# Will this change to a Trainium2 kernel pass its check?

The kernel runs 3 model parts in a row (bertb, ebf, cerebras) on the 8 cores of one Trainium2 chip. It is written with Tile and Bass and kept as a source tree under src/, which a build step joins into one file. The check builds it, runs it in the instruction-level simulator with the race detector on, and compares the outputs with a reference. The source before the change passes.

## The change

~~~diff
--- a/src/bertb/attend_order.py
+++ b/src/bertb/attend_order.py
@@ -1,7 +1,6 @@
 from src.bertb import attend, project
 from src.bertb.attend import CHUNKS, N_KEY
 from src.bertb.config import SEG0, T
-from src.common import tables
 PIECES = [(c, u, piece) for c in range(len(CHUNKS)) for u in range(len(attend.units(c))) for piece in range(3)]
 EARLY = 18
 VALUES = [(c, i) for c in range(3) for i in range(project.CHUNKS[c][1] // 128)]
@@ -26,7 +25,6 @@
     nc.tensor.wait_ge(s.act, n.act)
     nc.tensor.wait_ge(s.dve, n.dve)
     nc.tensor.wait_ge(s.pool, 12)
-    tables.load(k, tables.LOG_EXP)
     nc.scalar.wait_ge(s.pe, n.pe)
     nc.vector.wait_ge(s.pe, n.pe)
     for edge in (slice(SEG0 - 4, SEG0), slice(T, T + 8)):
--- a/src/bertb/load.py
+++ b/src/bertb/load.py
@@ -2,13 +2,13 @@
 from src.bertb.config import D, SEG0, SEGS, WIN
 from src.bertb.plan import B_DOWN, B_O, PE_OUT
 def first(k):
-    load(k, k.nc.sync, 0, ("x0", "wk"))
-    load(k, k.nc.scalar, 1, ("x1", "wk", "wq", "x3", "wv"))
+    load(k, k.nc.sync, 0, ("x1", "wk"))
+    load(k, k.nc.scalar, 1, ("x0", "wk", "wq", "x2", "wv"))
     k.nc.sync.wait_ge(k.s.dve, 1)
     for i, name in enumerate("kqv"):
         b = bass.AP(k.ins[f"bertb_b_{name}"], 0, [[192, 1], [1, 192]])
         k.nc.sync.dma_start(out=k.t["rows0"][0:1, 192 * i : 192 * i + 192], in_=b).then_inc(k.s.first["row"], 16)
-    load(k, k.nc.sync, 0, ("wq", "x2", "x4", "wv"))
+    load(k, k.nc.sync, 0, ("wq", "x3", "x4", "wv"))
 def load(k, engine, half, names):
     tiles = k.ins["bertb_x"][:, :].rearrange("(t p) d -> p t d", p=128)
     for name in names:
--- a/src/bertb/plan.py
+++ b/src/bertb/plan.py
@@ -21,6 +21,7 @@
         ("gm_bm", [120, 2, D], BF16, 70208),
         ("pm", [128, 12], F32, 73280),
         ("nm", [128, 16], BF16, 73344),
+        ("bkq", [128, 3], F32, 73376),
         ("y0a", [128, 384], BF16, 73568),
         ("y0b", [120, D], BF16, 75104),
     ]
@@ -41,7 +42,7 @@
         ("tmp1", [120, D], F32, 29952),
     ]
     return A.table(arena, A.WORK, A.END, first + over_xs + ffn)
-PE_PROJECT, PE_ATTEND, PE_VEC, PE_OUT, PE_NORM, PE_UP, PE_DOWN, PE_END = 1, 17, 20, 23, 25, 29, 53, 58
+PE_PROJECT, PE_ATTEND, PE_VEC, PE_OUT, PE_NORM, PE_UP, PE_DOWN, PE_END = 1, 18, 21, 24, 26, 30, 54, 59
 ATT = {"sc": 48, "mx": 48, "nm": 16, "rw": 16, "rc": 5, "st": 50, "ex": 50, "av": 50, "mv": 5}
 B_KQV, B_O, B_DOWN = 0, 576, 1344
 def units(ins):
--- a/src/bertb/project.py
+++ b/src/bertb/project.py
@@ -1,10 +1,12 @@
 from concourse import bass
 from src.bertb.config import HALF, HEAD, SEG0, T
 from src.bertb.plan import B_KQV, PE_ATTEND
-from src.common.mm import accumulate
-from src.common.types import ACT, ALU
+from src.common import tables
+from src.common.mm import accumulate, warm
+from src.common.tally import Tally
+from src.common.types import ACT, ALU, U32
 CHUNKS = ((0, 512), (512, 512), (1024, 256))
-SELECT = 8
+ON_ACT = (1, 3, 5, 7)
 def frames(k, n):
     nc, s, t = k.nc, k.s, k.t
     nc.gpsimd.wait_ge(s.pool, n.pool)
@@ -17,67 +19,79 @@
     for name in ("ka", "kb"):
         nc.gpsimd.memset(t[name][64:65, :], 1.0).then_inc(s.pool, 1)
     return n._replace(pool=n.pool + 8)
-def select(k, n):
-    nc, s, par = k.nc, k.s, k.t["par"]
-    rows = k.t["rows0"][0:1, B_KQV : B_KQV + 576].rearrange("p (i c) -> p i c", i=3)
-    nc.vector.wait_ge(s.first["row"], 48)
-    nc.vector.wait_ge(s.dve, n.dve)
-    for i, (w, p) in enumerate([(rows, 1)] + [(k.t["wkqv"][:, i], 128) for i in range(3)]):
-        if i:
-            nc.vector.wait_ge(s.first["w" + "kqv"[i - 1]], 32)
-        nc.vector.tensor_scalar(w[:, :, 0:64], w[:, :, 0:64], par[0:p, 1:2], None, ALU.mult).then_inc(s.dve, 1)
-        nc.vector.wait_ge(s.dve, n.dve + 2 * i + 1)
-        nc.vector.scalar_tensor_tensor(w[:, :, 0:64], w[:, :, 128:192], par[0:p, 0:1], w[:, :, 0:64], ALU.mult, ALU.add).then_inc(s.dve, 1)
-def transposes(k, n, lo, hi):
-    nc, s, t = k.nc, k.s, k.t
-    for i in range(lo, hi):
-        bank = i % 4
-        nc.tensor.wait_ge(s.first[f"x{i // 2}"], 16)
-        if i >= 4:
-            nc.tensor.wait_ge(s.act if i % 2 else s.dve, (n.act if i % 2 else n.dve) + evacs(i - 4))
-        for c in range(6):
-            op = nc.tensor.transpose(k.arena.bank16(bank, 128, 128, 128 * c), t["xs"][:, i, 128 * c : 128 * c + 128], t["ident"][:])
-        op.then_inc(s.pe, 1)
-        src = k.arena.bank16(bank, 128, 768).rearrange("p (c q) -> p c q", c=6)
-        dst = t["xT"][:, :, 128 * i : 128 * i + 128]
-        pe = n.pe + i + 2 * (i // 4) + 1
-        if i % 2:
-            nc.scalar.wait_ge(s.pe, pe)
-            nc.scalar.copy(dst, src).then_inc(s.act, 1)
-        else:
-            nc.vector.wait_ge(s.pe, pe)
-            nc.vector.tensor_copy(dst, src).then_inc(s.dve, 1)
-def evacs(i):
-    return i // 2 + 1 + 2 * (i // 4) + (SELECT if i % 2 == 0 and i >= 4 else 0)
-def chunk(k, n, c):
-    nc, s, t = k.nc, k.s, k.t
+def emit(k, n):
+    y = Tally(k, n)
+    tables.load(k, tables.LOG_EXP)
+    warm(k, 6, 5)
+    k.nc.tensor.wait_ge(k.s.pool, 4)
+    tiles = {}
+    for i in range(4):
+        tile(k, y, tiles, i)
+    heads = {"row": select(k, y, k.t["rows0"][0:1, B_KQV : B_KQV + 576].rearrange("p (i c) -> p i c", i=3), ("row", 48))}
+    heads["k"] = select(k, y, k.t["wkqv"][:, 0], ("wk", 32))
+    biases(k, y, heads["row"])
+    heads["q"] = select(k, y, k.t["wkqv"][:, 1], ("wq", 32))
+    chunk(k, y, tiles, 0, 0, heads["k"])
+    chunk(k, y, tiles, 0, 1, heads["q"])
+    for i in range(4, 10):
+        tile(k, y, tiles, i)
+    chunk(k, y, tiles, 1, 0)
+    select(k, y, k.t["wkqv"][:, 2], ("wv", 32))
+    chunk(k, y, tiles, 1, 1)
+    chunk(k, y, tiles, 2, 0)
+    chunk(k, y, tiles, 2, 1)
+    assert y.n.pe == PE_ATTEND
+    return y.n
+def select(k, y, w, arrived):
+    rows, i, _ = w.shape
+    k.nc.vector.wait_ge(k.s.first[arrived[0]], arrived[1])
+    mask = k.t["par"][0:rows, 0:1].bitcast(U32).unsqueeze(1).broadcast_to([rows, i, 64])
+    y.wait(k.nc.vector, ("dve", y.n.dve))
+    return y.up("dve", k.nc.vector.copy_predicated(w[:, :, 0:64], mask, w[:, :, 128:192]))
+def biases(k, y, row):
+    nc, t = k.nc, k.t
+    y.wait(nc.tensor, row)
+    for j in range(2):
+        op = nc.tensor.matmul(
+            k.arena.bank(7, 128, 1, j), t["rows0"][:, B_KQV + 192 * j : B_KQV + 192 * j + 128], t["ones"][:, 0:1], start=True, stop=True
+        )
+    y.wait(nc.vector, y.up("pe", op))
+    y.up("dve", nc.vector.tensor_copy(t["bkq"][:, 0:2], k.arena.bank(7, 128, 2)))
+    y.up("dve", nc.vector.tensor_scalar(t["bkq"][:, 2:3], k.arena.bank(7, 128, 1, 1), 0.125, None, ALU.mult))
+def tile(k, y, tiles, i):
+    nc, t = k.nc, k.t
+    bank = i % 4
+    nc.tensor.wait_ge(k.s.first[f"x{i // 2}"], 16)
+    if i >= 4:
+        y.wait(nc.tensor, tiles[i - 4])
+    for c in range(6):
+        op = nc.tensor.transpose(k.arena.bank16(bank, 128, 128, 128 * c), t["xs"][:, i, 128 * c : 128 * c + 128], t["ident"][:])
+    there = y.up("pe", op)
+    src = k.arena.bank16(bank, 128, 768).rearrange("p (c q) -> p c q", c=6)
+    dst = t["xT"][:, :, 128 * i : 128 * i + 128]
+    if i in ON_ACT:
+        y.wait(nc.scalar, there)
+        tiles[i] = y.up("act", nc.scalar.copy(dst, src))
+    else:
+        y.wait(nc.vector, there)
+        tiles[i] = y.up("dve", nc.vector.tensor_copy(dst, src))
+def chunk(k, y, tiles, c, j, weights=None):
+    nc, t = k.nc, k.t
     lo, size = CHUNKS[c]
-    done = min(4 * c + 4, 10)
-    for j in range(2):
-        g = 2 * c + j
-        if c == 0:
-            nc.tensor.wait_ge(s.dve, n.dve + 2 + 4 + 2 * j)
-        if j == 0:
-            nc.tensor.wait_ge(s.act, n.act + done // 2 + g)
-            nc.tensor.wait_ge(s.dve, n.dve + done // 2 + g + (SELECT if c else 0))
-        ps = k.arena.bank(4 + g % 4, 128, size)
-        accumulate(nc, ps, [(t["wkqv"][:, j, i, 0:128], t["xT"][:, i, lo : lo + size]) for i in range(6)], stop=False)
-        bias = t["rows0"][:, B_KQV + 192 * j : B_KQV + 192 * j + 128]
-        accumulate(nc, ps, [(bias, t["ones"][:, 0:size])], start=False).then_inc(s.pe, 1)
-        nc.vector.wait_ge(s.pe, n.pe + done + g + 1)
-        nc.scalar.wait_ge(s.pe, n.pe + done + g + 1)
-        a, b = (t["ka"], t["kb"]) if j == 0 else (t["qa"], t["qbn"])
-        scale = 0.125 if j else 1.0
-        nc.vector.tensor_scalar(a[0:64, lo : lo + size], ps[0:64], scale, None, ALU.mult).then_inc(s.dve, 1)
-        nc.scalar.activation(out=b[0:64, lo : lo + size], in_=ps[64:128], func=ACT.Copy, scale=scale).then_inc(s.act, 1)
-def emit(k, n):
-    k.nc.tensor.wait_ge(k.s.pool, 4)
-    for c in range(3):
-        transposes(k, n, 4 * c, min(4 * c + 4, 10))
-        if c == 0:
-            select(k, n._replace(dve=n.dve + 2))
-        chunk(k, n, c)
-    return n._replace(pe=n.pe + 16, act=n.act + 11, dve=n.dve + 11 + SELECT)
+    g = 2 * c + j
+    y.wait(nc.tensor, *[tiles[i] for i in range(lo // 128, (lo + size) // 128)], *([weights] if weights else []))
+    if g >= 4:
+        y.wait(nc.tensor, *tiles["out"][g - 4])
+    ps = k.arena.bank(4 + g % 4, 128, size)
+    there = y.up("pe", accumulate(nc, ps, [(t["wkqv"][:, j, i, 0:128], t["xT"][:, i, lo : lo + size]) for i in range(6)]))
+    y.wait(nc.vector, there)
+    y.wait(nc.scalar, there)
+    bias, a, b = t["bkq"], (t["ka"], t["qa"])[j][0:64, lo : lo + size], (t["kb"], t["qbn"])[j][0:64, lo : lo + size]
+    second = (0.125, ALU.mult) if j else (None, ALU.bypass)
+    out = [y.up("dve", nc.vector.tensor_scalar(a, ps[0:64], bias[0:64, j : j + 1], second[0], ALU.add, second[1]))]
+    scale = 0.125 if j else 1.0
+    out.append(y.up("act", nc.scalar.activation(out=b, in_=ps[64:128], func=ACT.Identity, bias=bias[64:128, 2 * j : 2 * j + 1], scale=scale)))
+    tiles.setdefault("out", []).append(out)
 def values(k, n, c, i):
     nc, s, t = k.nc, k.s, k.t
     lo, size = CHUNKS[c]
--- /dev/null
+++ b/src/common/tally.py
@@ -0,0 +1,16 @@
+class Tally:
+    def __init__(self, k, n):
+        self.s, self.n = k.s, n
+    def up(self, name, op):
+        self.n = self.n._replace(**{name: getattr(self.n, name) + 1})
+        op.then_inc(getattr(self.s, name), 1)
+        return name, getattr(self.n, name)
+    def wait(self, engine, *marks):
+        last = {}
+        for name, count in marks:
+            last[name] = max(count, last.get(name, 0))
+        for name, count in last.items():
+            engine.wait_ge(getattr(self.s, name), count)
+    def sem(self, mark):
+        return getattr(self.s, mark[0]), mark[1]
+
~~~

## Review

The diff rewrites the emit of src/bertb/project.py around a Tally class and adds a tile bkq. From the diff's hunk on that file, this read asks what the old code counted and waited for.

~~~text
$ cat -n src/bertb/project.py | sed -n '1,80p'
1	from concourse import bass
2	from src.bertb.config import HALF, HEAD, SEG0, T
3	from src.bertb.plan import B_KQV, PE_ATTEND
4	from src.common.mm import accumulate
5	from src.common.types import ACT, ALU
6	CHUNKS = ((0, 512), (512, 512), (1024, 256))
7	SELECT = 8
8	def frames(k, n):
9	    nc, s, t = k.nc, k.s, k.t
10	    nc.gpsimd.wait_ge(s.pool, n.pool)
11	    for name in ("qa", "ka", "kb", "qb"):
12	        nc.gpsimd.memset(t[name][64:128, :], 0.0).then_inc(s.pool, 1)
13	    nc.gpsimd.wait_ge(s.pool, n.pool + 4)
14	    for head in range(2):
15	        nc.gpsimd.memset(t["vab"][:, :, head, HEAD:], 1.0).then_inc(s.pool, 1)
16	    nc.gpsimd.wait_ge(s.pool, n.pool + 6)
17	    for name in ("ka", "kb"):
18	        nc.gpsimd.memset(t[name][64:65, :], 1.0).then_inc(s.pool, 1)
19	    return n._replace(pool=n.pool + 8)
20	def select(k, n):
21	    nc, s, par = k.nc, k.s, k.t["par"]
22	    rows = k.t["rows0"][0:1, B_KQV : B_KQV + 576].rearrange("p (i c) -> p i c", i=3)
23	    nc.vector.wait_ge(s.first["row"], 48)
24	    nc.vector.wait_ge(s.dve, n.dve)
25	    for i, (w, p) in enumerate([(rows, 1)] + [(k.t["wkqv"][:, i], 128) for i in range(3)]):
26	        if i:
27	            nc.vector.wait_ge(s.first["w" + "kqv"[i - 1]], 32)
28	        nc.vector.tensor_scalar(w[:, :, 0:64], w[:, :, 0:64], par[0:p, 1:2], None, ALU.mult).then_inc(s.dve, 1)
29	        nc.vector.wait_ge(s.dve, n.dve + 2 * i + 1)
30	        nc.vector.scalar_tensor_tensor(w[:, :, 0:64], w[:, :, 128:192], par[0:p, 0:1], w[:, :, 0:64], ALU.mult, ALU.add).then_inc(s.dve, 1)
31	def transposes(k, n, lo, hi):
32	    nc, s, t = k.nc, k.s, k.t
33	    for i in range(lo, hi):
34	        bank = i % 4
35	        nc.tensor.wait_ge(s.first[f"x{i // 2}"], 16)
36	        if i >= 4:
37	            nc.tensor.wait_ge(s.act if i % 2 else s.dve, (n.act if i % 2 else n.dve) + evacs(i - 4))
38	        for c in range(6):
39	            op = nc.tensor.transpose(k.arena.bank16(bank, 128, 128, 128 * c), t["xs"][:, i, 128 * c : 128 * c + 128], t["ident"][:])
40	        op.then_inc(s.pe, 1)
41	        src = k.arena.bank16(bank, 128, 768).rearrange("p (c q) -> p c q", c=6)
42	        dst = t["xT"][:, :, 128 * i : 128 * i + 128]
43	        pe = n.pe + i + 2 * (i // 4) + 1
44	        if i % 2:
45	            nc.scalar.wait_ge(s.pe, pe)
46	            nc.scalar.copy(dst, src).then_inc(s.act, 1)
47	        else:
48	            nc.vector.wait_ge(s.pe, pe)
49	            nc.vector.tensor_copy(dst, src).then_inc(s.dve, 1)
50	def evacs(i):
51	    return i // 2 + 1 + 2 * (i // 4) + (SELECT if i % 2 == 0 and i >= 4 else 0)
52	def chunk(k, n, c):
53	    nc, s, t = k.nc, k.s, k.t
54	    lo, size = CHUNKS[c]
55	    done = min(4 * c + 4, 10)
56	    for j in range(2):
57	        g = 2 * c + j
58	        if c == 0:
59	            nc.tensor.wait_ge(s.dve, n.dve + 2 + 4 + 2 * j)
60	        if j == 0:
61	            nc.tensor.wait_ge(s.act, n.act + done // 2 + g)
62	            nc.tensor.wait_ge(s.dve, n.dve + done // 2 + g + (SELECT if c else 0))
63	        ps = k.arena.bank(4 + g % 4, 128, size)
64	        accumulate(nc, ps, [(t["wkqv"][:, j, i, 0:128], t["xT"][:, i, lo : lo + size]) for i in range(6)], stop=False)
65	        bias = t["rows0"][:, B_KQV + 192 * j : B_KQV + 192 * j + 128]
66	        accumulate(nc, ps, [(bias, t["ones"][:, 0:size])], start=False).then_inc(s.pe, 1)
67	        nc.vector.wait_ge(s.pe, n.pe + done + g + 1)
68	        nc.scalar.wait_ge(s.pe, n.pe + done + g + 1)
69	        a, b = (t["ka"], t["kb"]) if j == 0 else (t["qa"], t["qbn"])
70	        scale = 0.125 if j else 1.0
71	        nc.vector.tensor_scalar(a[0:64, lo : lo + size], ps[0:64], scale, None, ALU.mult).then_inc(s.dve, 1)
72	        nc.scalar.activation(out=b[0:64, lo : lo + size], in_=ps[64:128], func=ACT.Copy, scale=scale).then_inc(s.act, 1)
73	def emit(k, n):
74	    k.nc.tensor.wait_ge(k.s.pool, 4)
75	    for c in range(3):
76	        transposes(k, n, 4 * c, min(4 * c + 4, 10))
77	        if c == 0:
78	            select(k, n._replace(dve=n.dve + 2))
79	        chunk(k, n, c)
80	    return n._replace(pe=n.pe + 16, act=n.act + 11, dve=n.dve + 11 + SELECT)
~~~

The old emit counted 16 PE, 11 ACT and 19 DVE increments and took bias from rows0 by matmul. Following the diff's hunk on src/bertb/plan.py, this read asks which bytes surround bkq at 73376 and which tiles live there.

~~~text
$ cat -n src/bertb/plan.py | sed -n '1,75p'
1	from concourse import bass
2	from src.bertb.config import D, HALF, LOC, T, WIDE
3	from src.common import arena as A
4	from src.common.stream import Unit, by_chunks
5	from src.common.types import BF16, F32
6	PAD = T + 8
7	def tensors(arena):
8	    first = [
9	        ("xs", [128, 10, D], BF16, 0),
10	        ("xT", [128, 6, PAD], BF16, 15360),
11	        ("wkqv", [128, 3, 6, 192], BF16, 30816),
12	        ("ka", [128, T], BF16, 42336),
13	        ("kb", [128, T], BF16, 44896),
14	        ("qa", [128, T], BF16, 47456),
15	        ("qbn", [64, PAD], BF16, 50016),
16	        ("qb", [128, 8 * HALF], BF16, 52608),
17	        ("vab", [128, 10, 2, 128], BF16, 54080),
18	        ("recv", [128, 8, WIDE], BF16, 59200),
19	        ("rows0", [128, 2112], BF16, 62272),
20	        ("own", [120, 2, D], BF16, 67136),
21	        ("gm_bm", [120, 2, D], BF16, 70208),
22	        ("pm", [128, 12], F32, 73280),
23	        ("nm", [128, 16], BF16, 73344),
24	        ("y0a", [128, 384], BF16, 73568),
25	        ("y0b", [120, D], BF16, 75104),
26	    ]
27	    over_xs = [
28	        ("pt", [128, 4, 512], BF16, 0),
29	        ("mixa", [64, PAD], BF16, 4096),
30	        ("send", [128, 8, LOC], BF16, 6688),
31	        ("rinv", [64, 512], F32, 9632),
32	        ("kept", [64, 2, 480], F32, 11680),
33	    ]
34	    ffn = [
35	        ("zhat0", [128, 384], BF16, 15392),
36	        ("zhat1", [120, D], BF16, 16896),
37	        ("x1T", [128, 6, WIDE], BF16, 18432),
38	        ("hidT", [128, 24, WIDE], BF16, 20736),
39	        ("tmp0", [128, 384], F32, 15392),
40	        ("gm_bm0", [128, 2, 384], BF16, 33024),
41	        ("tmp1", [120, D], F32, 29952),
42	    ]
43	    return A.table(arena, A.WORK, A.END, first + over_xs + ffn)
44	PE_PROJECT, PE_ATTEND, PE_VEC, PE_OUT, PE_NORM, PE_UP, PE_DOWN, PE_END = 1, 17, 20, 23, 25, 29, 53, 58
45	ATT = {"sc": 48, "mx": 48, "nm": 16, "rw": 16, "rc": 5, "st": 50, "ex": 50, "av": 50, "mv": 5}
46	B_KQV, B_O, B_DOWN = 0, 576, 1344
47	def units(ins):
48	    wo, up, down = ins["bertb_w_o"], ins["bertb_w_up"], ins["bertb_w_down"]
49	    lo, hi = slice(0, 64), slice(64, 128)
50	    out = []
51	    for h in range(2):
52	        a = bass.AP(wo, 128 * h * D, [[D, 64], [192 * D, 4], [1, D]])
53	        b = bass.AP(wo, 64 * D, [[D, 64], [192 * D, 4], [1, D]])
54	        out.append(Unit(f"bertb_wo{h}", [128, 4, D], [(lo, a), (hi, b)], PE_NORM))
55	    for b in range(4):
56	        src = up[:, 768 * b : 768 * b + 768].rearrange("(k p) n -> p k n", p=128)
57	        out.append(Unit(f"bertb_up{b}", [128, 6, 768], by_chunks(src, 3), PE_UP + 6 * b + 6))
58	    for b in range(4):
59	        src = down[768 * b : 768 * b + 768, :].rearrange("(k p) n -> p k n", p=128)
60	        out.append(Unit(f"bertb_down{b}", [128, 6, D], by_chunks(src, 3), PE_DOWN + b + 2))
61	    return out
~~~

bkq starts where nm ends (73344 plus 16 entries of 2 bytes is 73376) and its 12 bytes end at 73388, below y0a at 73568, so this table has room. Following warm, tables.load, par, ident and PE_ATTEND from the diff, this search asks where each is defined or used in src.

~~~text
$ grep -rnE '\bwarm\(|tables\.load|"par"|"ident"|PE_ATTEND|PE_PROJECT|"ones"|LOG_EXP|project\.|load\.first' src
src/ebf/norm_in.py:9:    norm.stats(nc, s, n.dve, n.pool, halves(x), t["stat"], LOC, 16, EPS, t["par"], shift=False)
src/ebf/norm_in.py:11:    warm(k, 5, 8)
src/ebf/norm_in.py:13:    transpose.to_psum(nc, s, k.arena, t["xhat"], t["ident"], LOC, (0, 1))
src/ebf/hand.py:13:    norm.stats(nc, s, n.dve, n.pool, halves(x), t["stat"], m, 0, EPS, t["par"], shift=False)
src/ebf/hand.py:21:        op = nc.tensor.transpose(k.arena.bank16(0, 128, m, m * c), t["xhat3"][:, 128 * c : 128 * c + 128], t["ident"][0:m, 0:m])
src/ebf/hand.py:23:    warm(k, 2, 7)
src/ebf/mlp.py:11:    norm.stats(nc, s, n.dve, n.pool, x, t["stat"], OWN, 0, EPS, t["par"], shift=False)
src/ebf/mlp.py:19:    transpose.to_psum(nc, s, k.arena, t["xhat2"], t["ident"], OWN, (0, 1))
src/ebf/mlp.py:46:        accumulate(nc, ps, [(t["ident"][0:OWN, :], t["x2"][:, part])], stop=False)
src/ebf/mlp.py:47:        accumulate(nc, ps, [(t["ones"][:, 0:128], t["rows1"][:, B_DOWN + 384 * b : B_DOWN + 384 * b + 384])], start=False, stop=False)
src/ebf/project.py:47:    accumulate(nc, ps, [(t["ones"][:, 0:128], t["rows1"][:, B_V + 384 * b : B_V + 384 * b + 384])], stop=False)
src/ebf/merge.py:14:        op = nc.tensor.transpose(k.arena.bank16(c // 3, 128, LOC, LOC * (c % 3)), t["mixn"][0:LOC, 128 * c : 128 * c + 128], t["ident"][0:LOC, 0:LOC])
src/ebf/merge.py:41:        nc.vector.tensor_scalar(t["pairT"][:, :, edge], t["pairT"][:, :, edge], t["par"][:, side : side + 1], None, ALU.mult).then_inc(s.dve, 1)
src/ebf/merge.py:51:        accumulate(nc, ps, [(t["ones"][:, 0:128], t["rows1"][:, B_MERGE + 384 * b : B_MERGE + 384 * b + 384])], start=False, stop=False)
src/ebf/merge.py:65:    tables.load(k, tables.SILU)
src/ebf/gate.py:32:    ones = k.t["ones"][:, 0:128]
src/ebf/gate.py:48:    accumulate(nc, var, [(t["sq"][:, c, :], t["ones"][:, 0:1]) for c in range(12)]).then_inc(s.pe, 1)
src/ebf/gate.py:52:    nc.gpsimd.tensor_tensor(t["var_g"][:, 1:2], t["var_g"][:, 0:1], t["par"][0:LOC, 4:5], ALU.pow).then_inc(s.pool, 1)
src/ebf/gate.py:54:    nc.vector.tensor_scalar(t["diag_g"][:], t["ident"][0:LOC, 0:LOC], t["var_g"][:, 1:2], None, ALU.mult).then_inc(s.dve, 1)
src/ebf/gate.py:75:        nc.vector.tensor_scalar(t["uT"][:, :, edge], t["uT"][:, :, edge], t["par"][:, side : side + 1], None, ALU.mult).then_inc(s.dve, 1)
src/ebf/plan.py:12:PE_ATTEND = PE_SCALE + 1
src/ebf/plan.py:13:PE_PROJECT = PE_ATTEND + 6
src/ebf/plan.py:14:PE_MERGE = PE_PROJECT + 9
src/ebf/plan.py:70:        return Unit(f"ebf_bias{b}", [LOC, 6, D], parts[0:2], PE_ATTEND + 2 + 4 * b, parts[2])
src/ebf/plan.py:80:        out.append(Unit(f"ebf_out{b}", [128, 6, D], by_chunks(rows("out", D * b, D * b + D), 3), PE_PROJECT + 3))
src/ebf/taps.py:20:    k.nc.gpsimd.tensor_copy(k.t["sel"][:, 0:OWN].rearrange("p (g q) -> p g q", g=3), own(k.t["ident"][0:LOC, 0:LOC])).then_inc(k.s.pool, 1)
src/ebf/taps.py:36:        eye = t["ident"][:].unsqueeze(1).broadcast_to(shape)
src/ebf/attend.py:43:        op = nc.tensor.transpose(k.arena.bank16(4 + h % 2, 128, 128, 128 * g), t["prob"][:, h % 2, 128 * g : 128 * g + 128], t["ident"][:])
src/ebf/attend.py:68:    tables.load(k, tables.LOG_EXP)
src/schedule.py:50:    load.first(k)
src/schedule.py:62:    n = project.frames(k, n)
src/schedule.py:63:    n = project.emit(k, n)
src/schedule.py:64:    n = project.half_of_b(k, n)
src/schedule.py:74:    n = vec.transpose(nc, s, n, k.arena, t["vec_rows"], t["ident"], t["vec"], 4)
src/schedule.py:76:    stream.load(nc, s, [u for u in k.u.values() if 0 < u.after <= ebf_plan.PE_PROJECT])
src/schedule.py:90:    n = ebf_project.keys_values(k, n)
src/schedule.py:91:    ebf_project.send(k, n)
src/schedule.py:96:    n = ebf_project.queries(k, n)
src/schedule.py:106:    stream.load(k.nc, k.s, [u for u in k.u.values() if u.after > ebf_plan.PE_PROJECT])
src/schedule.py:132:    n = cer_project.emit(k, n)
(101 lines in all)
~~~

The search named src/schedule.py 50 to 132 for load.first, frames, emit, half_of_b and the later PE_PROJECT loads; par and ones were not shown being filled. Reading on from there, this asks what runs before emit and what follows it.

~~~text
$ cat -n src/schedule.py | sed -n '1,80p'
1	from contextlib import ExitStack
2	from src.bertb import attend_order, ffn, load, mix, norms, output, project
3	from src.bertb import plan as bertb_plan
4	from src.cerebras import attend as cer_attend
5	from src.cerebras import fold
6	from src.cerebras import load as cer_load
7	from src.cerebras import mlp as cer_mlp
8	from src.cerebras import out as cer_out
9	from src.cerebras import output as cer_output
10	from src.cerebras import plan as cer_plan
11	from src.cerebras import project as cer_project
12	from src.common import arena as A
13	from src.common import consts, exchange, sems, stream, vec
14	from src.common.kernel import Kernel
15	from src.common.types import BF16, Counts
16	from src.ebf import attend as ebf_attend
17	from src.ebf import gate, hand, merge, mlp, norm_in, taps
18	from src.ebf import load as ebf_load
19	from src.ebf import output as ebf_output
20	from src.ebf import plan as ebf_plan
21	from src.ebf import project as ebf_project
22	def run(tc, ins, outs):
23	    nc = tc.nc
24	    with ExitStack() as stack:
25	        arena = A.Arena(nc, stack)
26	        t = consts.tensors(arena) | bertb_plan.tensors(arena) | ebf_plan.tensors(arena)
27	        early, late = t | cer_plan.early(arena), cer_plan.tensors(arena)
28	        t = early | late
29	        shapes = {"y0": [1280, 768], "y1": [768, 768], "y1_all": [256, 768], "xpad": [264, 768], "pbpad": [12, ebf_plan.PB]}
30	        dram = {name: nc.dram_tensor(f"{name}_rows", shape, BF16) for name, shape in shapes.items()}
31	        k = Kernel(nc, sems.alloc(tc), t, {}, arena, ins, dram)
32	        d0, d1 = k.s.done
33	        first = [x[:] for x in early.values()] + [arena.psum[:]] + [dram[x][:] for x in ("y1", "y1_all", "xpad", "pbpad")]
34	        with tc.tile_critical(name="bertb_ebf", done={(d0, 1): [dram["y0"][:]], (d0, 2): first}):
35	            first_loads(k)
36	            pid = nc.sync.partition_id()
37	            k.u.update(stream.place(arena, bertb_plan.units(ins) + ebf_plan.units(ins, dram["pbpad"], pid) + cer_plan.units(ins, pid)))
38	            first += [u.tensor[:] for u in k.u.values()]
39	            n = bertb(k, pid)
40	            n = ebf(k, n, pid)
41	        store(nc, tc, pid, [(outs[0][:, :], dram["y0"][:, :])])
42	        last = [x[:] for name, x in late.items() if name != "y2_all0"] + [t[name][:] for name in cer_plan.FROM_BEFORE]
43	        last += [u.tensor[:] for u in k.u.values() if u.name.startswith("cerebras")] + [arena.psum[:], dram["y1_all"][:]]
44	        with tc.tile_critical(name="cerebras", done={(d1, 1): [dram["y1"][:]], (d1, 2): [t["y2_all0"][:]], (d1, 3): last}):
45	            cerebras(k, n, pid)
46	        pairs = [(outs[2][128 * i : 128 * i + 128, :], t[f"y2_all{i}"][:]) for i in range(2)]
47	        store(nc, tc, pid, [(outs[1][:, :], dram["y1"][:, :])] + pairs)
48	def first_loads(k):
49	    consts.load_id(k.nc, k.s, k.t)
50	    load.first(k)
51	def bertb(k, pid):
52	    nc, s, t = k.nc, k.s, k.t
53	    n = consts.emit(nc, s, Counts(), k.arena, t)
54	    early = [u for u in k.u.values() if not u.after]
55	    stream.load(nc, s, early[:6])
56	    load.rows_sync(k)
57	    load.own_sync(k, pid)
58	    stream.load(nc, s, early[6:])
59	    vec.load(nc, s, k.ins, t["vec_rows"])
60	    cer_load.columns(k, pid)
61	    ebf_load.position_bias(k)
62	    n = project.frames(k, n)
63	    n = project.emit(k, n)
64	    n = project.half_of_b(k, n)
65	    n = attend_order.emit(k, n)
66	    n = ffn.pads(k, n)
67	    n = mix.send_segs(k, n)
68	    n = mix.send_rest(k, n)
69	    padded = n.pool
70	    n = ffn.zero_rows(k, n)
71	    load.late_sync(k)
72	    ebf_load.rows(k, n.pool)
73	    ffn.residual(k)
74	    n = vec.transpose(nc, s, n, k.arena, t["vec_rows"], t["ident"], t["vec"], 4)
75	    n = ffn.project(k, n, padded)
76	    stream.load(nc, s, [u for u in k.u.values() if 0 < u.after <= ebf_plan.PE_PROJECT])
77	    projected = n.pe
78	    n = norms.norm_a(k, n)
79	    exchange.grant(k, "kv_free", pe=projected)
80	    normed = n.dve
~~~

Schedule lines 62 to 64 run frames, emit and half_of_b in that order. From par, ones and ident in the diff, this asks which lines of src/common/consts.py fill those tiles.

~~~text
$ grep -rnE 'def |wait_ge|then_inc|par\b|ones|ident|73|WORK' src/common/consts.py
4:def tensors(arena):
8:            ("ident", [128, 128], BF16, 0),
10:            ("ones", [128, 512], BF16, 512),
13:            ("par", [128, 8], F32, 3840),
20:def load_id(nc, s, t):
21:    nc.sync.dma_start(out=t["pid"][0:1], in_=bass.AP(nc.partition_id_tensor, 0, [[1, 1], [1, 1]])).then_inc(s.first["pid"], 16)
22:def emit(nc, s, n, arena, t):
23:    nc.vector.memset(t["rows0"][:], 0.0).then_inc(s.dve, 1)
24:    nc.vector.memset(t["vec_rows"][:], 0.0).then_inc(s.dve, 1)
25:    nc.vector.memset(t["ones"][:], 1.0).then_inc(s.dve, 1)
26:    nc.vector.memset(t["par"][:, 4:5], -0.5).then_inc(s.dve, 1)
27:    nc.gpsimd.memset(t["ident"][:], 0.0).then_inc(s.pool, 1)
28:    nc.gpsimd.memset(t["flip"][:], 0.0).then_inc(s.pool, 1)
29:    nc.gpsimd.wait_ge(s.pool, n.pool + 2)
30:    for name, base, step, width in (("ident", 0, -1, 128), ("flip", -119, 1, 128)):
33:        ).then_inc(s.pool, 1)
34:    par, row, bit = t["par"], t["id_row"], t["bit"]
35:    nc.vector.wait_ge(s.first["pid"], 16)
36:    nc.vector.tensor_copy(row[0:1, 0:1], t["pid"][0:1]).then_inc(s.dve, 1)
37:    nc.vector.tensor_scalar(bit[0:1], t["pid"][0:1], 1, None, ALU.bitwise_and).then_inc(s.dve, 1)
38:    nc.vector.wait_ge(s.dve, n.dve + 6)
39:    nc.vector.tensor_copy(row[0:1, 1:2], bit[0:1]).then_inc(s.dve, 1)
40:    nc.tensor.wait_ge(s.dve, n.dve + 7)
42:    nc.tensor.matmul(index, t["ones"][0:1, 0:128], row[0:1, :], start=True, stop=True).then_inc(s.pe, 1)
43:    nc.vector.wait_ge(s.pe, n.pe + 1)
44:    nc.vector.tensor_copy(par[:, 0:1], index[:, 1:2]).then_inc(s.dve, 1)
45:    nc.vector.tensor_scalar(par[:, 1:2], index[:, 1:2], -1.0, 1.0, ALU.mult, ALU.add).then_inc(s.dve, 1)
46:    nc.vector.tensor_scalar(par[:, 2:3], index[:, 0:1], 0.5, None, ALU.is_gt).then_inc(s.dve, 1)
47:    nc.vector.tensor_scalar(par[:, 3:4], index[:, 0:1], 6.5, None, ALU.is_lt).then_inc(s.dve, 1)
~~~

Consts lines 27 to 33 write ident on Pool with s.pool increments, and lines 22 to 47 fill ones and par on DVE. The new emit puts warm before the s.pool wait, so from that call this read asks what warm reads and writes.

~~~text
$ cat -n src/common/mm.py | sed -n '1,40p'
1	def accumulate(nc, out, pairs, start=True, stop=True, after=None):
2	    for i, (lhsT, rhs) in enumerate(pairs):
3	        op = nc.tensor.matmul(out, lhsT, rhs, start=start and i == 0, stop=stop and i == len(pairs) - 1)
4	        if after and i == 0:
5	            op.wait_op(after[0], after[1], "sem-ge")
6	    return op
7	def warm(k, bank, n):
8	    for _ in range(n):
9	        k.nc.tensor.matmul(k.arena.bank(bank, 128, 512), k.t["ident"][:], k.t["ones"][:], start=True, stop=True)
10	def pair(arena, bank, m):
11	    return arena.bank(bank, m, 1024).rearrange("p (b x) -> p b x", b=2)[:, :, 0:384]
12	def halves(ap):
13	    return ap.rearrange("p (b x) -> p b x", b=2)
14	def cols(vec, first, n):
15	    return [vec[:, first + i : first + i + 1] for i in range(n)]
~~~

Consts was shown in matching lines, without its byte table's remaining entries or its ending. From the same file, this read asks where par, ident and index lie, what s.pool reaches when ident is complete, and what counts emit returns.

~~~text
$ cat -n src/common/consts.py | sed -n '1,60p'
1	from concourse import bass
2	from src.common import arena as A
3	from src.common.types import ALU, BF16, F32, U32
4	def tensors(arena):
5	    return A.table(
6	        arena, A.CONST, A.DIAG,
7	        [
8	            ("ident", [128, 128], BF16, 0),
9	            ("flip", [128, 128], BF16, 256),
10	            ("ones", [128, 512], BF16, 512),
11	            ("vec", [128, 384], F32, 1536),
12	            ("vec_rows", [128, 3, 128], BF16, 3072),
13	            ("par", [128, 8], F32, 3840),
14	            ("pid", [128, 1], U32, 3872),
15	            ("id_row", [128, 2], BF16, 3904),
16	            ("bit", [128, 1], U32, 3936),
17	            ("stat", [128, 32], F32, 3968),
18	        ],
19	    )
20	def load_id(nc, s, t):
21	    nc.sync.dma_start(out=t["pid"][0:1], in_=bass.AP(nc.partition_id_tensor, 0, [[1, 1], [1, 1]])).then_inc(s.first["pid"], 16)
22	def emit(nc, s, n, arena, t):
23	    nc.vector.memset(t["rows0"][:], 0.0).then_inc(s.dve, 1)
24	    nc.vector.memset(t["vec_rows"][:], 0.0).then_inc(s.dve, 1)
25	    nc.vector.memset(t["ones"][:], 1.0).then_inc(s.dve, 1)
26	    nc.vector.memset(t["par"][:, 4:5], -0.5).then_inc(s.dve, 1)
27	    nc.gpsimd.memset(t["ident"][:], 0.0).then_inc(s.pool, 1)
28	    nc.gpsimd.memset(t["flip"][:], 0.0).then_inc(s.pool, 1)
29	    nc.gpsimd.wait_ge(s.pool, n.pool + 2)
30	    for name, base, step, width in (("ident", 0, -1, 128), ("flip", -119, 1, 128)):
31	        nc.gpsimd.affine_select(
32	            out=t[name][:], in_=t[name][:], compare_op=ALU.not_equal, fill=1.0, base=base, pattern=[[step, width]], channel_multiplier=1
33	        ).then_inc(s.pool, 1)
34	    par, row, bit = t["par"], t["id_row"], t["bit"]
35	    nc.vector.wait_ge(s.first["pid"], 16)
36	    nc.vector.tensor_copy(row[0:1, 0:1], t["pid"][0:1]).then_inc(s.dve, 1)
37	    nc.vector.tensor_scalar(bit[0:1], t["pid"][0:1], 1, None, ALU.bitwise_and).then_inc(s.dve, 1)
38	    nc.vector.wait_ge(s.dve, n.dve + 6)
39	    nc.vector.tensor_copy(row[0:1, 1:2], bit[0:1]).then_inc(s.dve, 1)
40	    nc.tensor.wait_ge(s.dve, n.dve + 7)
41	    index = arena.bank(7, 128, 2)
42	    nc.tensor.matmul(index, t["ones"][0:1, 0:128], row[0:1, :], start=True, stop=True).then_inc(s.pe, 1)
43	    nc.vector.wait_ge(s.pe, n.pe + 1)
44	    nc.vector.tensor_copy(par[:, 0:1], index[:, 1:2]).then_inc(s.dve, 1)
45	    nc.vector.tensor_scalar(par[:, 1:2], index[:, 1:2], -1.0, 1.0, ALU.mult, ALU.add).then_inc(s.dve, 1)
46	    nc.vector.tensor_scalar(par[:, 2:3], index[:, 0:1], 0.5, None, ALU.is_gt).then_inc(s.dve, 1)
47	    nc.vector.tensor_scalar(par[:, 3:4], index[:, 0:1], 6.5, None, ALU.is_lt).then_inc(s.dve, 1)
48	    return n._replace(pe=n.pe + 1, pool=n.pool + 4, dve=n.dve + 11)
~~~

Warm reads ident and ones into bank 6 without a wait or increment; the last Tensor wait in consts is s.dve 7 (line 40), while ident's last write is s.pool increment 3 and flip's is 4. Does any other Tensor wait or instruction of src/common stand between schedule lines 53 and 63, in particular in stream, vec or sems?

~~~text
$ grep -rnE 'tensor\.(wait_ge|matmul|transpose|drain)|pe\.wait|all_engine|barrier|for (e|engine) in' src/common
src/common/mm.py:3:        op = nc.tensor.matmul(out, lhsT, rhs, start=start and i == 0, stop=stop and i == len(pairs) - 1)
src/common/mm.py:9:        k.nc.tensor.matmul(k.arena.bank(bank, 128, 512), k.t["ident"][:], k.t["ones"][:], start=True, stop=True)
src/common/transpose.py:4:        op = nc.tensor.transpose(arena.bank16(banks[k // 3], 128, m, m * (k % 3)), x[0:m, 128 * k : 128 * k + 128], ident[0:m, 0:m])
src/common/consts.py:40:    nc.tensor.wait_ge(s.dve, n.dve + 7)
src/common/consts.py:42:    nc.tensor.matmul(index, t["ones"][0:1, 0:128], row[0:1, :], start=True, stop=True).then_inc(s.pe, 1)
src/common/vec.py:27:    nc.tensor.wait_ge(s.first["vec"], 16 * N_DMA)
src/common/vec.py:28:    nc.tensor.wait_ge(s.first["vec2"], 64)
src/common/vec.py:30:        nc.tensor.transpose(arena.bank16(bank, 128, 128, 128 * i), rows[:, i, :], ident[:]).then_inc(s.pe, 1)
~~~

In the bertb package that schedule lines 56 and 57 call, which lines put a wait on the Tensor engine or wait on s.pool, and does any of them run before emit?

~~~text
$ grep -rnE 'tensor\.wait_ge|wait_ge\((k\.)?s\.pool' src/bertb
src/bertb/mix.py:7:    nc.gpsimd.wait_ge(s.pool, n.pool)
src/bertb/mix.py:11:    nc.gpsimd.wait_ge(s.pool, n.pool + 1)
src/bertb/mix.py:18:    nc.gpsimd.wait_ge(s.pool, n.pool + 1)
src/bertb/attend_order.py:26:    nc.tensor.wait_ge(s.act, n.act)
src/bertb/attend_order.py:27:    nc.tensor.wait_ge(s.dve, n.dve)
src/bertb/attend_order.py:28:    nc.tensor.wait_ge(s.pool, 12)
src/bertb/attend_order.py:42:    nc.tensor.wait_ge(s.act, n.act + 3)
src/bertb/attend_order.py:56:                    nc.tensor.wait_ge(s.pool, n.pool)
src/bertb/project.py:10:    nc.gpsimd.wait_ge(s.pool, n.pool)
src/bertb/project.py:13:    nc.gpsimd.wait_ge(s.pool, n.pool + 4)
src/bertb/project.py:16:    nc.gpsimd.wait_ge(s.pool, n.pool + 6)
src/bertb/project.py:35:        nc.tensor.wait_ge(s.first[f"x{i // 2}"], 16)
src/bertb/project.py:37:            nc.tensor.wait_ge(s.act if i % 2 else s.dve, (n.act if i % 2 else n.dve) + evacs(i - 4))
src/bertb/project.py:59:            nc.tensor.wait_ge(s.dve, n.dve + 2 + 4 + 2 * j)
src/bertb/project.py:61:            nc.tensor.wait_ge(s.act, n.act + done // 2 + g)
src/bertb/project.py:62:            nc.tensor.wait_ge(s.dve, n.dve + done // 2 + g + (SELECT if c else 0))
src/bertb/project.py:74:    k.nc.tensor.wait_ge(k.s.pool, 4)
src/bertb/project.py:96:    nc.gpsimd.wait_ge(s.pool, n.pool)
src/bertb/project.py:100:    nc.gpsimd.wait_ge(s.pool, n.pool + 1)
src/bertb/project.py:109:    nc.gpsimd.wait_ge(s.pool, n.pool + 5)
src/bertb/ffn.py:23:    nc.tensor.wait_ge(s.first["own"], 64)
src/bertb/ffn.py:24:    nc.tensor.wait_ge(s.first["rows0"], 32)
src/bertb/ffn.py:25:    nc.tensor.wait_ge(s.att["mx"], ATT["mx"])
src/bertb/ffn.py:37:    nc.tensor.wait_ge(s.pool, pool)
src/bertb/ffn.py:42:            nc.tensor.wait_ge(s.rx[sem], 16)
src/bertb/ffn.py:52:    nc.tensor.wait_ge(s.dve, dve)
src/bertb/ffn.py:53:    nc.tensor.wait_ge(s.act, n.act)
src/bertb/ffn.py:78:                nc.tensor.wait_ge(s.act, n.act + h + 1)
src/bertb/attend.py:37:    nc.tensor.wait_ge(att["nm"], g + 1)
src/bertb/attend.py:39:        nc.tensor.wait_ge(att["mv"], c - 1)
src/bertb/attend.py:51:        nc.tensor.wait_ge(att["rc"], c + 1)
src/bertb/attend.py:87:            nc.vector.wait_ge(s.pool, n.pool + 4)
src/bertb/norms.py:17:    nc.vector.wait_ge(s.pool, n.pool + 2 + shift)
src/bertb/norms.py:31:    nc.tensor.wait_ge(s.dve, n.dve + 4)
src/bertb/norms.py:40:    nc.tensor.wait_ge(s.act, n.act + 4)
src/bertb/norms.py:81:    nc.vector.wait_ge(s.pool, n.pool)
~~~

Following schedule lines 60 and 61, which call cer_load.columns and ebf_load.position_bias before emit: do src/cerebras/load.py lines put anything on the Tensor or Vector engine there?

~~~text
$ grep -rnE '^def |tensor\.|vector\.|wait_ge' src/cerebras/load.py
6:def columns(k, pid):
12:def zero(k, n):
13:    k.nc.gpsimd.wait_ge(k.s.dve, n.dve)
16:def rows(k, n, pid):
18:    nc.sync.wait_ge(k.s.pool, n.pool)
23:def masks(k, n):
26:    nc.gpsimd.wait_ge(s.pool, n.pool + 1)
31:    nc.vector.wait_ge(s.pool, n.pool + 3)
32:    nc.vector.tensor_scalar(mask[:, 2, :], mask[:, 0, :], par[:, 1:2], None, ALU.mult).then_inc(s.dve, 1)
33:    nc.vector.wait_ge(s.dve, n.dve + 1)
34:    nc.vector.scalar_tensor_tensor(mask[:, 2, :], mask[:, 1, :], par[:, 0:1], mask[:, 2, :], ALU.mult, ALU.add).then_inc(s.dve, 1)
36:def residual(k, pid):
37:    k.nc.sync.wait_ge(k.s.rx["seg2"], 16)
~~~

The other call before emit is ebf_load.position_bias, at schedule line 61. This read of src/ebf/load.py asks which engines it uses and whether it holds the Tensor engine for s.pool.

~~~text
$ cat -n src/ebf/load.py | sed -n '1,60p'
1	from concourse import bass
2	from src.ebf.plan import B_DOWN, B_MERGE, B_V, PB
3	def position_bias(k):
4	    nc, s, pad, pb = k.nc, k.s, k.dram["pbpad"], k.ins["ebf_pos_bias"]
5	    for lo, hi, src in ((4, 1539, 0), (0, 4, 0), (1539, PB, 0)):
6	        nc.sync.dma_start(out=pad[:, lo:hi], in_=pb[:, src : src + hi - lo]).then_inc(s.first["pbpad"], 16)
7	    nc.sync.wait_ge(s.first["pbpad"], 48)
8	def rows(k, pool):
9	    nc, s = k.nc, k.s
10	    nc.sync.wait_ge(s.pool, pool)
11	    for col, name in ((B_V, "ebf_b_v"), (B_MERGE, "ebf_b_merge"), (B_DOWN, "ebf_b_mdown")):
12	        nc.sync.dma_start(out=k.t["rows1"][0:1, col : col + 768], in_=bass.AP(k.ins[name], 0, [[768, 1], [1, 768]])).then_inc(s.first["row1"], 16)
~~~

No Tensor or Vector line appeared for cerebras columns, and position_bias is on sync. In the common and bertb lists, no Tensor wait on s.pool stands between consts line 42 and project line 74. The new warm stands before that wait. Stream's placement of units was not read. Does the check report the unordered read of ident?

## Verdict

1. The change puts warm(k, 6, 5) before the Tensor wait for s.pool 4 in the emit of src/bertb/project.py. The matmuls of warm read ident and ones and write bank 6 (mm.py:9).
2. Pool writes ident: a memset (consts.py:27), then affine_select for ident, third of four s.pool increments (lines 30 to 33).
3. Before, project.py:74 held Tensor for s.pool 4 ahead of the first read of ident, the transposes.
4. Now the last Tensor wait before warm is s.dve 7 (consts.py:40). It covers ones (line 25). The DVE lines before it wait for s.first pid and s.dve, not s.pool. The greps over src/common and src/bertb, and the cerebras and ebf load files, show no other such wait.
5. PSUM: bank 6 is next written by chunk g=2 on the same engine. Bank 7's bias columns are read by DVE before tiles 4 and 6 are copied, which g=3 waits for. Closed.
6. Memory: bkq is 73376 to 73388, between nm's end and y0a at 73568. Closed inside that table.
7. Counts: 1 + 10 + 1 + 6 = 18 matches PE_ATTEND.
8. Open and lighter: the copy_predicated mask type, the Identity activation's table, the counts in half_of_b and the input queues.
9. The weightiest risk is step 4: nothing orders the Pool writes of ident with warm's reads, so a data race is likely reported.

Forecast: data race.

## The check

~~~text
tile_stack_bertb_ebf_cerebras.py: 49 modules, 2191 lines
E   concourse.bass_interp.WorkerRaceCondition: Worker process crashed during simulation: 1 (exit code 1), 2 (exit code 1), 3 (exit code 1), 4 (exit code 1), 5 (exit code 1), 6 (exit code 1), 7 (exit code 1), 8 (exit code 1)
E   Worker 1 raised bass_rust.RaceCondition: Single-core race (core 0)
E   READ(timed_kernel/ident_94) without proper synchronization with prior op WRITE(timed_kernel/ident_94) which is Pool instruction #5, but this READ is only synchronized with Pool instructions through #4.
E   Prior Instruction I-257 :  PL Memset out=[dt.bfloat16@timed_kernel/ident_94_set:[[128, 128], [1, 128]]] mode=Const constant=0  update:S[pool]++1 layer=timed_kernel
E   Current Instruction I-359 :  PE Matmult out=[dt.float32@psum_set+3072:[[4096, 128], [1, 512]]] in=[dt.bfloat16@timed_kernel/ones_96_set:[[512, 128], [1, 512]], dt.bfloat16@timed_kernel/ident_94_set:[[128, 128], [1, 128]]] start_tensor_calc=True stop_tensor_calc=True tile_size=(128, 128) tile_position=(0, 0)  layer=timed_kernel
E   Prior WRITE AP: PhysicalAccessPattern(ap=[[128, 128], [1, 128]], offset=0, dtype=dt.bfloat16, dynamic_ap_info=None, memref='timed_kernel/ident_94', memsetref='timed_kernel/ident_94_set', shape_register=None, bass_ap=None)
E   Current READ AP: PhysicalAccessPattern(ap=[[128, 128], [1, 128]], offset=0, dtype=dt.bfloat16, dynamic_ap_info=None, memref='timed_kernel/ident_94', memsetref='timed_kernel/ident_94_set', shape_register=None, bass_ap=None)
E   Shadow view of prior WRITE:4
E   Shadow view of current READ:4
E   Prior Instruction Traceback:
E     File "test_sim_stack_bertb_ebf_cerebras.py", line 1161, in test_tile_stack_bertb_ebf_cerebras
E       _rtest()
E     File "test_sim_stack_bertb_ebf_cerebras.py", line 867, in test_tile_stack_bertb_ebf_cerebras
E       _ret = tile_stack_bertb_ebf_cerebras_kernel(tc, ins, outs)
E     File "src/main.py:15, in tile_stack_bertb_ebf_cerebras_kernel
E       schedule__run(tc, ins, outs)
E     File "src/schedule.py:39, in schedule__run
E       n = schedule__bertb(k, pid)
E     File "src/schedule.py:53, in schedule__bertb
E       n = common_consts__emit(nc, s, common_types__Counts(), k.arena, t)
E     File "src/common/consts.py:27, in common_consts__emit
E       nc.gpsimd.memset(t["ident"][:], 0.0).then_inc(s.pool, 1)
E   Current Instruction Traceback:
E     File "test_sim_stack_bertb_ebf_cerebras.py", line 1161, in test_tile_stack_bertb_ebf_cerebras
E       _rtest()
E     File "test_sim_stack_bertb_ebf_cerebras.py", line 867, in test_tile_stack_bertb_ebf_cerebras
E       _ret = tile_stack_bertb_ebf_cerebras_kernel(tc, ins, outs)
E     File "src/main.py:15, in tile_stack_bertb_ebf_cerebras_kernel
E       schedule__run(tc, ins, outs)
E     File "src/schedule.py:39, in schedule__run
E       n = schedule__bertb(k, pid)
E     File "src/schedule.py:63, in schedule__bertb
E       n = bertb_project__emit(k, n)
E     File "src/bertb/project.py:25, in bertb_project__emit
E       common_mm__warm(k, 6, 5)
E     File "src/common/mm.py:9, in common_mm__warm
E       k.nc.tensor.matmul(k.arena.bank(bank, 128, 512), k.t["ident"][:], k.t["ones"][:], start=True, stop=True)
E   caused by RuntimeError: in instruction I-359: OpDebugInfo(OpDebugInfoData { op_name: None, tensorizer_id: None, filename: Some("tile_stack_bertb_ebf_cerebras.py"), lineno: Some(53), bass_funcname: Some("common_mm__warm"), kernel_name: Some("test_tile_stack_bertb_ebf_cerebras:timed_kernel"), 
E   (The other workers' errors are in this exception's `raised`, and on stderr.)
1 failed
~~~

## Finding the cause

The check reported the data race on ident between the Pool memset of consts.py:27 and the warm matmul of mm.py:9. This patch swaps two lines of emit in src/bertb/project.py. Does the kernel pass once the s.pool wait stands ahead of warm?

The message names a Tensor matmul (I-359, from warm, mm.py:9, called at project.py:25) that reads ident without order after the Pool memset I-257 of consts.py:27. Pool counts s.pool 1 and 2 with the memsets of ident and flip, then 3 and 4 with the affine_selects of lines 30 to 33. Tensor's last wait before warm is s.dve 7 at consts.py:40, and the DVE lines before it do not wait for s.pool, so nothing carries the Pool writes to Tensor. The change placed warm(k, 6, 5) ahead of the emit's wait for s.pool 4, which in the old source preceded the first transposes. Setting that wait ahead of warm orders both writes of ident before its reads and keeps the five warming matmuls.

~~~diff
--- a/src/bertb/project.py
+++ b/src/bertb/project.py
@@ -22,8 +22,8 @@
 def emit(k, n):
     y = Tally(k, n)
     tables.load(k, tables.LOG_EXP)
+    k.nc.tensor.wait_ge(k.s.pool, 4)
     warm(k, 6, 5)
-    k.nc.tensor.wait_ge(k.s.pool, 4)
     tiles = {}
     for i in range(4):
         tile(k, y, tiles, i)
~~~

The race on ident should disappear, and the kernel likely passes. Among the points not closed by reading are the mask type of copy_predicated on BF16 data, the Identity activation's table and the counts in half_of_b; a failure there would carry another message.

~~~text
tile_stack_bertb_ebf_cerebras.py: 49 modules, 2191 lines
E   concourse.bass_interp.WorkerRaceCondition: Worker process crashed during simulation: 1 (exit code 1), 2 (exit code 1), 3 (exit code 1), 4 (exit code 1), 5 (exit code 1), 6 (exit code 1), 7 (exit code 1), 8 (exit code 1)
E   Worker 1 raised bass_rust.RaceCondition: Single-core race (core 0)
E   READ(timed_kernel/bkq_119) without proper synchronization with prior op WRITE(timed_kernel/bkq_119) which is DVE instruction #16, but this READ is only synchronized with DVE instructions through #15.
E   Prior Instruction I-411 : DVE TensorCopy wait:S[pe]>=6 out=[dt.float32@timed_kernel/bkq_119_set:[[3, 128], [1, 2]]] in=[dt.float32@psum_set+3584:[[4096, 128], [1, 2]]]  update:S[dve]++1 layer=timed_kernel
E   Current Instruction I-427 : ACT Activation wait:S[pe]>=7 out=[dt.bfloat16@timed_kernel/kb_108_set:[[1280, 64], [1, 512]]] in=[dt.float32@psum_set+264192:[[4096, 64], [1, 512]], dt.float32@timed_kernel/bkq_119_set+192:[[3, 64], [1, 1]], 1, 0] func=ActivationFunctionType.Identity  update:S[act]++1 layer=timed_kernel
E   Prior WRITE AP: PhysicalAccessPattern(ap=[[3, 128], [1, 2]], offset=0, dtype=dt.float32, dynamic_ap_info=None, memref='timed_kernel/bkq_119', memsetref='timed_kernel/bkq_119_set', shape_register=None, bass_ap=None)
E   Current READ AP: PhysicalAccessPattern(ap=[[3, 64], [1, 1]], offset=192, dtype=dt.float32, dynamic_ap_info=None, memref='timed_kernel/bkq_119', memsetref='timed_kernel/bkq_119_set', shape_register=None, bass_ap=None)
E   Shadow view of prior WRITE:110
E   Shadow view of current READ:135
E   Prior Instruction Traceback:
E     File "test_sim_stack_bertb_ebf_cerebras.py", line 1161, in test_tile_stack_bertb_ebf_cerebras
E       _rtest()
E     File "test_sim_stack_bertb_ebf_cerebras.py", line 867, in test_tile_stack_bertb_ebf_cerebras
E       _ret = tile_stack_bertb_ebf_cerebras_kernel(tc, ins, outs)
E     File "src/main.py:15, in tile_stack_bertb_ebf_cerebras_kernel
E       schedule__run(tc, ins, outs)
E     File "src/schedule.py:39, in schedule__run
E       n = schedule__bertb(k, pid)
E     File "src/schedule.py:63, in schedule__bertb
E       n = bertb_project__emit(k, n)
E     File "src/bertb/project.py:32, in bertb_project__emit
E       bertb_project__biases(k, y, heads["row"])
E     File "src/bertb/project.py:59, in bertb_project__biases
E       y.up("dve", nc.vector.tensor_copy(t["bkq"][:, 0:2], k.arena.bank(7, 128, 2)))
E   Current Instruction Traceback:
E     File "test_sim_stack_bertb_ebf_cerebras.py", line 1161, in test_tile_stack_bertb_ebf_cerebras
E       _rtest()
E     File "test_sim_stack_bertb_ebf_cerebras.py", line 867, in test_tile_stack_bertb_ebf_cerebras
E       _ret = tile_stack_bertb_ebf_cerebras_kernel(tc, ins, outs)
E     File "src/main.py:15, in tile_stack_bertb_ebf_cerebras_kernel
E       schedule__run(tc, ins, outs)
E     File "src/schedule.py:39, in schedule__run
E       n = schedule__bertb(k, pid)
E     File "src/schedule.py:63, in schedule__bertb
E       n = bertb_project__emit(k, n)
E     File "src/bertb/project.py:34, in bertb_project__emit
E       bertb_project__chunk(k, y, tiles, 0, 0, heads["k"])
E     File "src/bertb/project.py:93, in bertb_project__chunk
E       out.append(y.up("act", nc.scalar.activation(out=b, in_=ps[64:128], func=common_types__ACT.Identity, bias=bias[64:128, 2 * j : 2 * j + 1], scale=scale)))
E   caused by RuntimeError: in instruction I-427: OpDebugInfo(OpDebugInfoData { op_name: None, tensorizer_id: None, filename: Some("tile_stack_bertb_ebf_cerebras.py"), lineno: Some(458), bass_funcname: Some("bertb_project__chunk"), kernel_name: Some("test_tile_stack_bertb_ebf_cerebras:timed_kernel"), 
E   (The other workers' errors are in this exception's `raised`, and on stderr.)
1 failed
~~~

No: the ident race is gone, but the race detector now names bkq, written by DVE instruction 16 and read by the Identity activation that is ordered only through 15. This read of lines 22 to 101 of src/bertb/project.py in the changed kernel asks which marks chunk waits for.

~~~text
$ cat -n src/bertb/project.py | sed -n '22,101p'
22	def emit(k, n):
23	    y = Tally(k, n)
24	    tables.load(k, tables.LOG_EXP)
25	    k.nc.tensor.wait_ge(k.s.pool, 4)
26	    warm(k, 6, 5)
27	    tiles = {}
28	    for i in range(4):
29	        tile(k, y, tiles, i)
30	    heads = {"row": select(k, y, k.t["rows0"][0:1, B_KQV : B_KQV + 576].rearrange("p (i c) -> p i c", i=3), ("row", 48))}
31	    heads["k"] = select(k, y, k.t["wkqv"][:, 0], ("wk", 32))
32	    biases(k, y, heads["row"])
33	    heads["q"] = select(k, y, k.t["wkqv"][:, 1], ("wq", 32))
34	    chunk(k, y, tiles, 0, 0, heads["k"])
35	    chunk(k, y, tiles, 0, 1, heads["q"])
36	    for i in range(4, 10):
37	        tile(k, y, tiles, i)
38	    chunk(k, y, tiles, 1, 0)
39	    select(k, y, k.t["wkqv"][:, 2], ("wv", 32))
40	    chunk(k, y, tiles, 1, 1)
41	    chunk(k, y, tiles, 2, 0)
42	    chunk(k, y, tiles, 2, 1)
43	    assert y.n.pe == PE_ATTEND
44	    return y.n
45	def select(k, y, w, arrived):
46	    rows, i, _ = w.shape
47	    k.nc.vector.wait_ge(k.s.first[arrived[0]], arrived[1])
48	    mask = k.t["par"][0:rows, 0:1].bitcast(U32).unsqueeze(1).broadcast_to([rows, i, 64])
49	    y.wait(k.nc.vector, ("dve", y.n.dve))
50	    return y.up("dve", k.nc.vector.copy_predicated(w[:, :, 0:64], mask, w[:, :, 128:192]))
51	def biases(k, y, row):
52	    nc, t = k.nc, k.t
53	    y.wait(nc.tensor, row)
54	    for j in range(2):
55	        op = nc.tensor.matmul(
56	            k.arena.bank(7, 128, 1, j), t["rows0"][:, B_KQV + 192 * j : B_KQV + 192 * j + 128], t["ones"][:, 0:1], start=True, stop=True
57	        )
58	    y.wait(nc.vector, y.up("pe", op))
59	    y.up("dve", nc.vector.tensor_copy(t["bkq"][:, 0:2], k.arena.bank(7, 128, 2)))
60	    y.up("dve", nc.vector.tensor_scalar(t["bkq"][:, 2:3], k.arena.bank(7, 128, 1, 1), 0.125, None, ALU.mult))
61	def tile(k, y, tiles, i):
62	    nc, t = k.nc, k.t
63	    bank = i % 4
64	    nc.tensor.wait_ge(k.s.first[f"x{i // 2}"], 16)
65	    if i >= 4:
66	        y.wait(nc.tensor, tiles[i - 4])
67	    for c in range(6):
68	        op = nc.tensor.transpose(k.arena.bank16(bank, 128, 128, 128 * c), t["xs"][:, i, 128 * c : 128 * c + 128], t["ident"][:])
69	    there = y.up("pe", op)
70	    src = k.arena.bank16(bank, 128, 768).rearrange("p (c q) -> p c q", c=6)
71	    dst = t["xT"][:, :, 128 * i : 128 * i + 128]
72	    if i in ON_ACT:
73	        y.wait(nc.scalar, there)
74	        tiles[i] = y.up("act", nc.scalar.copy(dst, src))
75	    else:
76	        y.wait(nc.vector, there)
77	        tiles[i] = y.up("dve", nc.vector.tensor_copy(dst, src))
78	def chunk(k, y, tiles, c, j, weights=None):
79	    nc, t = k.nc, k.t
80	    lo, size = CHUNKS[c]
81	    g = 2 * c + j
82	    y.wait(nc.tensor, *[tiles[i] for i in range(lo // 128, (lo + size) // 128)], *([weights] if weights else []))
83	    if g >= 4:
84	        y.wait(nc.tensor, *tiles["out"][g - 4])
85	    ps = k.arena.bank(4 + g % 4, 128, size)
86	    there = y.up("pe", accumulate(nc, ps, [(t["wkqv"][:, j, i, 0:128], t["xT"][:, i, lo : lo + size]) for i in range(6)]))
87	    y.wait(nc.vector, there)
88	    y.wait(nc.scalar, there)
89	    bias, a, b = t["bkq"], (t["ka"], t["qa"])[j][0:64, lo : lo + size], (t["kb"], t["qbn"])[j][0:64, lo : lo + size]
90	    second = (0.125, ALU.mult) if j else (None, ALU.bypass)
91	    out = [y.up("dve", nc.vector.tensor_scalar(a, ps[0:64], bias[0:64, j : j + 1], second[0], ALU.add, second[1]))]
92	    scale = 0.125 if j else 1.0
93	    out.append(y.up("act", nc.scalar.activation(out=b, in_=ps[64:128], func=ACT.Identity, bias=bias[64:128, 2 * j : 2 * j + 1], scale=scale)))
94	    tiles.setdefault("out", []).append(out)
95	def values(k, n, c, i):
96	    nc, s, t = k.nc, k.s, k.t
97	    lo, size = CHUNKS[c]
98	    tiles = size // 128
99	    free = (s.act, n.act + 1) if c == 2 and i == 0 else None
100	    ps, first = k.arena.bank(4 + c % 2, 128, 128, 128 * i), lo + 128 * i
101	    accumulate(nc, ps, [(t["xT"][:, j, first : first + 128], t["wkqv"][:, 2, j, 0:128]) for j in range(6)], stop=False, after=free)
~~~

The bertb list showed that attend_order.py waits for s.act, s.dve and s.pool 12 before attention. This read asks which counts those waits take.

~~~text
$ cat -n src/bertb/attend_order.py | sed -n '1,70p'
1	from src.bertb import attend, project
2	from src.bertb.attend import CHUNKS, N_KEY
3	from src.bertb.config import SEG0, T
4	PIECES = [(c, u, piece) for c in range(len(CHUNKS)) for u in range(len(attend.units(c))) for piece in range(3)]
5	EARLY = 18
6	VALUES = [(c, i) for c in range(3) for i in range(project.CHUNKS[c][1] // 128)]
7	def step(j):
8	    if j < 29:
9	        return (j - EARLY) * 10 // 11
10	    if j < 37:
11	        return 10 + (j - 29) * 10 // 8
12	    return j - 17 if j < 42 else 26 + (j - 42) * 3 // 2
13	def ahead(c, i):
14	    out = [(attend.score, *PIECES[j]) for j in range(EARLY, len(PIECES)) if step(j) == N_KEY * c + i]
15	    if i in (5, 6) and c + 1 < len(CHUNKS):
16	        u = len(attend.units(c + 1))
17	        out += [(attend.turn, c + 1, j) for j in range(u) if (j == u - 1) == (i == 6)]
18	    return out
19	def run(k, item):
20	    item[0](k, *item[1:])
21	    if item[0] is attend.score and item[3] == 2:
22	        attend.negate(k, *item[1:3])
23	def emit(k, n):
24	    nc, s = k.nc, k.s
25	    nc.tensor.wait_ge(s.act, n.act)
26	    nc.tensor.wait_ge(s.dve, n.dve)
27	    nc.tensor.wait_ge(s.pool, 12)
28	    nc.scalar.wait_ge(s.pe, n.pe)
29	    nc.vector.wait_ge(s.pe, n.pe)
30	    for edge in (slice(SEG0 - 4, SEG0), slice(T, T + 8)):
31	        nc.vector.memset(k.t["mixa"][:, edge], 0.0)
32	    for j, piece in enumerate(PIECES[:EARLY]):
33	        run(k, (attend.score, *piece))
34	        if j % 2:
35	            project.values(k, n, *VALUES[j // 2])
36	    project.values(k, n, *VALUES[-1])
37	    for u in range(4):
38	        attend.turn(k, 0, u)
39	    attend.row_copy(k, 0)
40	    nc.tensor.wait_ge(s.act, n.act + 3)
41	    n = n._replace(pe=n.pe + 3, act=n.act + 3)
42	    for e in range(3):
43	        attend.turned(k, e)
44	    for c in range(len(CHUNKS)):
45	        for i in range(N_KEY):
46	            attend.exponential(k, c, i)
47	            if i == 1 and c:
48	                attend.log_sum(k, n, c - 1)
49	            if i == 3 and c:
50	                attend.inverse(k, n, c - 1)
51	                attend.mix(k, n, c - 1)
52	            for item in ahead(c, i):
53	                if item == (attend.score, 2, 0, 0):
54	                    nc.tensor.wait_ge(s.pool, n.pool)
55	                run(k, item)
56	            if i == 6 and c + 1 < len(CHUNKS):
57	                attend.row_copy(k, c + 1)
58	            attend.product(k, c, i)
59	            if N_KEY * c + i + 3 < N_KEY * len(CHUNKS):
60	                attend.turned(k, N_KEY * c + i + 3)
61	    attend.log_sum(k, n, c)
62	    attend.inverse(k, n, c)
63	    attend.mix(k, n, c)
64	    return n._replace(act=n.act + 2 * len(CHUNKS), dve=n.dve + 4)
~~~

Lines 58 to 93 show that chunk's Scalar and Vector waits are on the PE mark alone; half_of_b was not in those lines, and attend_order waits for the returned act and dve totals. The patch makes biases return its last DVE mark. Does the kernel pass once chunk's two readers of bkq wait for it?

The message names bkq: DVE instruction 16 (project.py:59) writes it, and the Identity activation of chunk(0, 0) on ACT (line 93) reads it. The DVE count is 11 after consts, 13 after tiles 0 and 2, 14 and 15 after the row and k selects, then 16 and 17 for the two writes of biases. Tensor waits before chunk(0, 0) for the k select's mark, 15, so the s.pe 7 that ACT waits for carries order through DVE 15. Chunk's own Vector wait before line 91 is on PE alone, but the q select (lines 33 and 49) has already made Vector wait for s.dve 17. The change replaced the bias matmul by bkq, but biases returned no mark. A wait for mark 17 on Scalar and Vector, ahead of the first chunk, orders both writes.

~~~diff
--- a/src/bertb/project.py
+++ b/src/bertb/project.py
@@ -29,8 +29,10 @@
         tile(k, y, tiles, i)
     heads = {"row": select(k, y, k.t["rows0"][0:1, B_KQV : B_KQV + 576].rearrange("p (i c) -> p i c", i=3), ("row", 48))}
     heads["k"] = select(k, y, k.t["wkqv"][:, 0], ("wk", 32))
-    biases(k, y, heads["row"])
+    bias = biases(k, y, heads["row"])
     heads["q"] = select(k, y, k.t["wkqv"][:, 1], ("wq", 32))
+    y.wait(k.nc.scalar, bias)
+    y.wait(k.nc.vector, bias)
     chunk(k, y, tiles, 0, 0, heads["k"])
     chunk(k, y, tiles, 0, 1, heads["q"])
     for i in range(4, 10):
@@ -57,7 +59,7 @@
         )
     y.wait(nc.vector, y.up("pe", op))
     y.up("dve", nc.vector.tensor_copy(t["bkq"][:, 0:2], k.arena.bank(7, 128, 2)))
-    y.up("dve", nc.vector.tensor_scalar(t["bkq"][:, 2:3], k.arena.bank(7, 128, 1, 1), 0.125, None, ALU.mult))
+    return y.up("dve", nc.vector.tensor_scalar(t["bkq"][:, 2:3], k.arena.bank(7, 128, 1, 1), 0.125, None, ALU.mult))
 def tile(k, y, tiles, i):
     nc, t = k.nc, k.t
     bank = i % 4
~~~

The race on bkq should disappear, since ACT and DVE hold for s.dve 17 before any reader of bkq. The kernel likely passes; half_of_b's counts and the numeric effect of copy_predicated and Identity remain unchecked by reading.

~~~text
tile_stack_bertb_ebf_cerebras.py: 49 modules, 2193 lines
Relative error of output 0 in the simulator: 3.541e-03
Relative error of output 1 in the simulator: 5.658e-03
Relative error of output 2 in the simulator: 6.468e-03
1 passed
~~~

The fix was run again with one part left out at a time (lines of the changed kernel):
- src/bertb/project.py:25: needed; without it: E   concourse.bass_interp.WorkerRaceCondition: Worker process crashed during simulation: 1 (exit code 1), 2 (exit code 1), 3 (exit code 1), 4 (exit code 1), 5 (exit code 1), 6 (exit code 1), 7 (exit c
- src/bertb/project.py:26: not needed, the check passes without it.
- src/bertb/project.py:32: needed; without it: E   NameError: name 'bias' is not defined
- src/bertb/project.py:34: needed; without it: E   concourse.bass_interp.WorkerRaceCondition: Worker process crashed during simulation: 1 (exit code 1), 2 (exit code 1), 3 (exit code 1), 4 (exit code 1), 5 (exit code 1), 6 (exit code 1), 7 (exit c
- src/bertb/project.py:60: needed; without it: E   TypeError: cannot unpack non-iterable NoneType object

What is left of the fix, which passes:

~~~diff
--- a/src/bertb/project.py
+++ b/src/bertb/project.py
@@ -22,6 +22,7 @@
 def emit(k, n):
     y = Tally(k, n)
     tables.load(k, tables.LOG_EXP)
+    k.nc.tensor.wait_ge(k.s.pool, 4)
     warm(k, 6, 5)
     k.nc.tensor.wait_ge(k.s.pool, 4)
     tiles = {}
@@ -29,8 +30,10 @@
         tile(k, y, tiles, i)
     heads = {"row": select(k, y, k.t["rows0"][0:1, B_KQV : B_KQV + 576].rearrange("p (i c) -> p i c", i=3), ("row", 48))}
     heads["k"] = select(k, y, k.t["wkqv"][:, 0], ("wk", 32))
-    biases(k, y, heads["row"])
+    bias = biases(k, y, heads["row"])
     heads["q"] = select(k, y, k.t["wkqv"][:, 1], ("wq", 32))
+    y.wait(k.nc.scalar, bias)
+    y.wait(k.nc.vector, bias)
     chunk(k, y, tiles, 0, 0, heads["k"])
     chunk(k, y, tiles, 0, 1, heads["q"])
     for i in range(4, 10):
@@ -57,7 +60,7 @@
         )
     y.wait(nc.vector, y.up("pe", op))
     y.up("dve", nc.vector.tensor_copy(t["bkq"][:, 0:2], k.arena.bank(7, 128, 2)))
-    y.up("dve", nc.vector.tensor_scalar(t["bkq"][:, 2:3], k.arena.bank(7, 128, 1, 1), 0.125, None, ALU.mult))
+    return y.up("dve", nc.vector.tensor_scalar(t["bkq"][:, 2:3], k.arena.bank(7, 128, 1, 1), 0.125, None, ALU.mult))
 def tile(k, y, tiles, i):
     nc, t = k.nc, k.t
     bank = i % 4
~~~

## Why

In src/bertb/project.py two orders were missing. Warm's matmuls on Tensor read ident ahead of the wait for s.pool 4; the first run reported a race with Pool's memset at consts.py:27. In the second run, ACT's Identity activation in chunk(0, 0) read bkq, ordered through DVE instruction 15, while instruction 16 writes it. With Scalar and Vector also waiting for s.dve 17, the third run passed; leaving both waits out brought a WorkerRaceCondition. The runs do not separate these two waits, though the q select already held Vector for 17.

The forecast of the first patch slipped in its list of open points: it left out the order of bkq's writes before ACT's read.

In these runs, cross-engine reads of ident and bkq raced where the reader's order stopped short of the write, and held where waits covered it.

Read before the verdict: src/bertb/project.py:1-80, src/bertb/plan.py:1-75, src/schedule.py:1-80, src/common/mm.py:1-40, src/common/consts.py:1-60, src/ebf/load.py:1-60.
